# Will this change to a Trainium2 kernel pass its check?

The kernel runs 3 model parts in a row (swinl, vae, smol135) on the 8 cores of one Trainium2 chip. It is written with Tile and Bass and kept as a source tree under src/, which a build step joins into one file. The check builds it, runs it in the instruction-level simulator with the race detector on, and compares the outputs with a reference. The source before the change passes.

## The change

~~~diff
--- a/src/common/consts.py
+++ b/src/common/consts.py
@@ -46,13 +46,14 @@
 def clear(k):
     k.dve.memset(k.t["vecrows1"], 0.0).then_inc(k.sem("consts.clear"), 1)
 def turn(k, part, bank):
-    rows, first = ROWS[part], part * ROWS[0]
+    rows = ROWS[part]
     k.pe.wait_ge(k.sem("consts"), 2)
     k.pe.wait_ge(*landed(k, (L_EARLY, L_LATE)[part]))
-    out = k.bank16[bank][:, :rows]
-    k.pe.transpose(out, k.t[f"vecrows{part}"][:rows, :], k.t["ident"][:rows, :rows]).then_inc(k.sem("vecs"), 1)
+    k.pe.transpose(k.bank16[bank][:, :rows], k.t[f"vecrows{part}"][:rows, :], k.t["ident"][:rows, :rows]).then_inc(k.sem("vecs"), 1)
+def keep(k, part, bank):
+    rows, first = ROWS[part], part * ROWS[0]
     k.dve.wait_ge(k.sem("vecs"), 2 * part + 1)
-    k.dve.tensor_copy(k.t["vecs"][:, first : first + rows], out).then_inc(k.sem("vecs"), 1)
+    k.dve.tensor_copy(k.t["vecs"][:, first : first + rows], k.bank16[bank][:, :rows]).then_inc(k.sem("vecs"), 1)
 def residual_tiles(k):
     k.dve.wait_ge(k.sem("consts"), 2)
     for tile, n in ((k.t["swinl.addA"], 96), (k.t["swinl.addB"], 64)):
--- a/src/schedule.py
+++ b/src/schedule.py
@@ -27,8 +27,8 @@
 def swinl(k):
     consts.make(k)
     consts.turn(k, 0, 7)
+    qkv.prepare(k)
     ln1.run(k)
-    qkv.prepare(k)
     hand.prepare(k)
     prep.constants(k)
     consts.residual_tiles(k)
@@ -37,6 +37,7 @@
     mixx.send(k, "attn.mixed")
     hand.pads(k)
     consts.turn(k, 1, 5)
+    consts.keep(k, 1, 5)
     wo.run(k)
     ln2.statistics(k)
     query.turn_weights(k)
--- a/src/smol135/plan.py
+++ b/src/smol135/plan.py
@@ -15,7 +15,7 @@
         ("smol.w_dn", [2, 576], BF, "conv2", "sffn"),
     ),
     *stack(
-        191424,
+        191808,
         ("smol.mixrows", [576], BF, "start", "sgather"),
         ("smol.parts", [576], F32, "start", "end"),
     ),
--- a/src/swinl/attn.py
+++ b/src/swinl/attn.py
@@ -24,20 +24,22 @@
         k.pe.wait_ge(k.sem("qkv.dve"), (4, 5, 6)[g])
         k.pe.wait_ge(k.sem("qkv.act"), (2, 4, 6)[g])
     pe.warm(k, k.bank[c.B_S[i % RING_S]][:, c.WIN :])
-    first = 288 - 32 * b
-    k.pe.matmul(out, t["flip"], t["swinl.bias"][:, g, first : first + c.WIN], start=True, stop=False)
-    k.pe.matmul(out, t["swinl.qbd"][:, g, b], t["swinl.kT"][:, g], start=False, stop=True).then_inc(k.sem("attn.scores"), 1)
+    bias, first = t["swinl.bias"][:, g], 288 - 32 * b
+    if i % 2:
+        k.pe.matmul(out[:, :64], t["flip"], bias[:, first + 256 : first + 320], start=True, stop=False, skip_group_check=True)
+        k.pe.matmul(out[:, 64:], t["flip"], bias[:, first : first + 256], start=False, stop=False, skip_group_check=True)
+    else:
+        k.pe.matmul(out, t["flip"], bias[:, first : first + 320], start=True, stop=False, skip_group_check=True)
+    keys = t["swinl.kT"][:, g, :320] if i % 2 else t["swinl.kT"][:, g, 64:]
+    k.pe.matmul(out, t["swinl.qbd"][:, g, b], keys, start=False, stop=True, skip_group_check=True).then_inc(k.sem("attn.scores"), 1)
 def turn(k, q):
-    bank, p = k.bank16[c.B_PT[q % RING_T]], k.t["swinl.p"]
+    bank, p = k.bank16[c.B_PT[q % RING_T]], k.t["swinl.p"].rearrange("p (q two) r -> p q (two r)", two=2)
     if q >= RING_T:
         k.pe.wait_ge(k.sem("attn.copy_act" if (q - RING_T) % 5 in ON_ACT else "attn.copy_dve"), copies(q - RING_T, (q - RING_T) % 5 in ON_ACT))
-    for odd in (0, 1):
-        i = 2 * q + odd
-        k.pe.wait_ge(k.sem("attn.scaled"), i + 1)
-        tile = p[:, i % RING_P]
-        for chunk in (0, 1):
-            k.pe.transpose(bank[:, 256 * chunk + 128 * odd : 256 * chunk + 128 * (odd + 1)], tile[:, 128 * chunk : 128 * (chunk + 1)], k.t["ident"])
-        last = k.pe.transpose(bank[64 * odd : 64 * odd + 64, 512:640], tile[:, 256:320], k.t["ident"])
+    k.pe.wait_ge(k.sem("attn.scaled"), 2 * q + 2)
+    for piece in range(5):
+        cols = slice(128 * piece, 128 * (piece + 1))
+        last = k.pe.transpose(bank[:, cols], p[:, q % (RING_P // 2), cols], k.t["ident"])
     last.then_inc(k.sem("attn.turned"), 1)
 def mix(k, g):
     v, pT, bank = k.t["swinl.v"], k.t["swinl.pT"][:, g % 2], k.bank[c.B_MIX[g % 2]]
@@ -56,13 +58,13 @@
             out = bank[32 * j : 32 * j + 32, : c.WIN]
             if step in (0, 2):
                 chunk = step // 2
-                rhs = pT[:, :, 256 * chunk : 256 * (chunk + 1)].rearrange("p q (o h u) -> p q o h u", o=2, h=4)[:, :, :, j]
+                rhs = pT.rearrange("p q (x u) -> p q x u", u=32)[:, :, 4 * chunk + j : 4 * chunk + j + 13 : 12]
                 lhsT = v[:, chunk, head]
                 out = out.rearrange("p (q o u) -> p q o u", q=5, o=2)
             else:
                 odd = step // 2
                 rows = slice(64 * odd, 64 * odd + 64)
-                rhs = pT[rows, :, 512 + 32 * j : 544 + 32 * j]
+                rhs = pT[rows, :, 256 + 32 * j : 288 + 32 * j]
                 lhsT = v[rows, 2, head]
                 out = out.rearrange("p (q o u) -> p q o u", q=5, o=2)[:, :, odd]
             last = k.pe.matmul(out, lhsT, rhs, start=step == 0, stop=step == 3)
@@ -80,6 +82,9 @@
             scores(k, s)
         if s >= LAG and (s - LAG) % 2 and (s - LAG) // 2 < PAIRS:
             q = (s - LAG) // 2
+            if s > c.TILES:
+                k.pe.wait_ge(k.sem("attn.exp"), 28)
+                pe.warm(k, k.bank[c.B_S[0]], 2)
             turn(k, q)
             if q % 5 == 0 and q:
                 mix(k, q // 5 - 1)
--- a/src/swinl/ln1.py
+++ b/src/swinl/ln1.py
@@ -1,4 +1,4 @@
-from src.common import norms
+from src.common import consts, norms, pe
 from src.common.consts import vec
 from src.common.dt import ACT, ALU
 from src.common.stream import landed
@@ -24,12 +24,14 @@
         k.pool.wait_ge(stats, 3 * (i + 1))
         norms.rstd(k, rs[:n, i, 0:1], mv[:n, i, 1:2], t["mhalf"][:n, 0:1], c.EPS, power, 2 * (i + 1))
     for i, n in enumerate(c.ROWS):
+        pe.warm(k, k.bank[c.B_Q], 4 if i == 0 else 2)
         k.pe.wait_ge(normed, i + 1)
         for kt in range(c.KT):
             out = k.bank16[kt][:, 128 * i : 128 * i + n]
             last = k.pe.transpose(out, xn[:n, i, 128 * kt : 128 * (kt + 1)], t["ident"][:n, :n])
             if i == 2:
                 last.then_inc(turned, 1)
+    consts.keep(k, 0, c.B_K)
     k.dve.wait_ge(k.sem("vecs"), 2)
     for kt in range(c.KT):
         src, gain, bias = k.bank16[kt][:, : c.WIN], vec(k, "swinl_g_a", kt), vec(k, "swinl_b_a", kt)
--- a/src/swinl/plan.py
+++ b/src/swinl/plan.py
@@ -16,7 +16,7 @@
         ("swinl.xn", [3, 768], BF, "ln1", "qkv"),
         ("swinl.hT", [6, 320], BF, "ln1", "attn"),
         ("swinl.qbd", [3, 10, 128], BF, "start", "attn"),
-        ("swinl.kT", [3, 320], BF, "qkv", "attn"),
+        ("swinl.kT", [3, 384], BF, "qkv", "attn"),
         ("swinl.v", [3, 384], BF, "qkv", "attn"),
         ("swinl.bias", [3, 608], BF, "start", "attn"),
         ("swinl.p", [6, 320], BF, "attn", "attn"),
@@ -31,7 +31,7 @@
         ("swinl.y0", [2, 768], BF, "down", "end"),
     ),
     *stack(
-        166592,
+        166976,
         ("swinl.mixT", [3, 320], BF, "attn", "wo"),
         ("swinl.mixall", [6, 160], BF, "start", "wo"),
         ("swinl.xr", [2, 768], BF, "start", "wo"),
--- a/src/swinl/qkv.py
+++ b/src/swinl/qkv.py
@@ -39,15 +39,16 @@
     last.then_inc(k.sem("qkv.act" if engine is k.act else "qkv.dve"), 1)
 def k_evacuate(k, g, at):
     k.act.wait_ge(k.sem("qkv.pe"), at)
-    out, src = k.t["swinl.kT"][:, g], k.bank[c.B_K][:, : c.WIN]
-    k.act.activation(out, src, ACT.Identity, bias=vec(k, "swinl_b_k", g)).then_inc(k.sem("qkv.act"), 1)
+    kT, src = k.t["swinl.kT"][:, g], k.bank[c.B_K][:, : c.WIN]
+    k.act.activation(kT[:, 64:], src, ACT.Identity, bias=vec(k, "swinl_b_k", g))
+    k.act.activation(kT[:, :64], src[:, 256:], ACT.Identity, bias=vec(k, "swinl_b_k", g)).then_inc(k.sem("qkv.act"), 1)
 def v_evacuate(k):
     k.dve.wait_ge(*landed(k, c.L_BV))
     for i in range(3):
         k.dve.wait_ge(k.sem("qkv.pe"), 3 + i)
         k.dve.tensor_tensor(k.t["swinl.v"][:, i], k.bank[c.B_V[i]][:, : c.HALF], k.t["swinl.bv"], ALU.add).then_inc(k.sem("qkv.dve"), 1)
 def prepare(k):
-    k.pool.memset(k.t["swinl.qbd"], 0.0).then_inc(k.sem("qkv.clear"), 1)
+    k.dve.memset(k.t["swinl.qbd"], 0.0).then_inc(k.sem("qkv.clear"), 1)
 def first(k):
     pe_ = k.pe
     for kt in range(c.KT):
--- a/src/vae/plan.py
+++ b/src/vae/plan.py
@@ -11,7 +11,7 @@
         ("vae.w_kT", [4, 512], BF, "start", "query"),
     ),
     *stack(
-        173504,
+        173888,
         ("vae.x2T", [8, 384], BF, "start", "vattn"),
         ("vae.x2rows", [8, 512], BF, "start", "vattn"),
         ("vae.all1", [8, 32], F32, "start", "gn1"),
~~~

## Review

The change touches attention scores, transposes, the vecs constants, the qbd clear and several stack offsets. What do the lines of src/swinl/attn.py set for the rings, semaphores and banks of the scores, turn and mix steps?

~~~text
$ cat -n src/swinl/attn.py | sed -n '1,80p'
1	from src.common import pe
2	from src.common.dt import ACT, ALU, AX
3	from src.common.stream import landed
4	from src.swinl import config as c
5	from src.swinl import qkv
6	LAG = 4
7	RING_S, RING_P, RING_T = 3, 6, 3
8	PAIRS = c.TILES // 2
9	ON_ACT = (1, 3)
10	LATER = {2: ("q", 1), 4: ("k", 1), 6: ("q", 2), 8: ("k", 2)}
11	def copies(q, on_act):
12	    mine = [p for p in range(5) if (p in ON_ACT) == on_act]
13	    return len(mine) * (q // 5) + sum(p <= q % 5 for p in mine)
14	def run(k):
15	    pe_program(k)
16	    dve_program(k)
17	    act_program(k)
18	def scores(k, i):
19	    g, b = divmod(i, c.BLOCKS)
20	    t, out = k.t, k.bank[c.B_S[i % RING_S]][:, : c.WIN]
21	    if i >= RING_S:
22	        k.pe.wait_ge(k.sem("attn.exp"), i - RING_S + 1)
23	    if b == 0:
24	        k.pe.wait_ge(k.sem("qkv.dve"), (4, 5, 6)[g])
25	        k.pe.wait_ge(k.sem("qkv.act"), (2, 4, 6)[g])
26	    pe.warm(k, k.bank[c.B_S[i % RING_S]][:, c.WIN :])
27	    first = 288 - 32 * b
28	    k.pe.matmul(out, t["flip"], t["swinl.bias"][:, g, first : first + c.WIN], start=True, stop=False)
29	    k.pe.matmul(out, t["swinl.qbd"][:, g, b], t["swinl.kT"][:, g], start=False, stop=True).then_inc(k.sem("attn.scores"), 1)
30	def turn(k, q):
31	    bank, p = k.bank16[c.B_PT[q % RING_T]], k.t["swinl.p"]
32	    if q >= RING_T:
33	        k.pe.wait_ge(k.sem("attn.copy_act" if (q - RING_T) % 5 in ON_ACT else "attn.copy_dve"), copies(q - RING_T, (q - RING_T) % 5 in ON_ACT))
34	    for odd in (0, 1):
35	        i = 2 * q + odd
36	        k.pe.wait_ge(k.sem("attn.scaled"), i + 1)
37	        tile = p[:, i % RING_P]
38	        for chunk in (0, 1):
39	            k.pe.transpose(bank[:, 256 * chunk + 128 * odd : 256 * chunk + 128 * (odd + 1)], tile[:, 128 * chunk : 128 * (chunk + 1)], k.t["ident"])
40	        last = k.pe.transpose(bank[64 * odd : 64 * odd + 64, 512:640], tile[:, 256:320], k.t["ident"])
41	    last.then_inc(k.sem("attn.turned"), 1)
42	def mix(k, g):
43	    v, pT, bank = k.t["swinl.v"], k.t["swinl.pT"][:, g % 2], k.bank[c.B_MIX[g % 2]]
44	    k.pe.wait_ge(k.sem("attn.copy_act"), copies(5 * g + 4, True))
45	    k.pe.wait_ge(k.sem("attn.copy_dve"), copies(5 * g + 4, False))
46	    if g == 0:
47	        k.pe.wait_ge(k.sem("qkv.act"), 6)
48	        k.pe.wait_ge(k.sem("qkv.dve"), 6)
49	    if g == 2:
50	        k.pe.wait_ge(k.sem("attn.mixed"), 1)
51	    for step in range(4):
52	        if step == 3:
53	            k.pe.wait_ge(k.sem("attn.half"), g + 1)
54	        for j in range(4):
55	            head = slice(128 * g + 32 * j, 128 * g + 32 * j + 32)
56	            out = bank[32 * j : 32 * j + 32, : c.WIN]
57	            if step in (0, 2):
58	                chunk = step // 2
59	                rhs = pT[:, :, 256 * chunk : 256 * (chunk + 1)].rearrange("p q (o h u) -> p q o h u", o=2, h=4)[:, :, :, j]
60	                lhsT = v[:, chunk, head]
61	                out = out.rearrange("p (q o u) -> p q o u", q=5, o=2)
62	            else:
63	                odd = step // 2
64	                rows = slice(64 * odd, 64 * odd + 64)
65	                rhs = pT[rows, :, 512 + 32 * j : 544 + 32 * j]
66	                lhsT = v[rows, 2, head]
67	                out = out.rearrange("p (q o u) -> p q o u", q=5, o=2)[:, :, odd]
68	            last = k.pe.matmul(out, lhsT, rhs, start=step == 0, stop=step == 3)
69	        if step == 1:
70	            last.then_inc(k.sem("attn.half"), 1)
71	    last.then_inc(k.sem("attn.mix"), 1)
72	def pe_program(k):
73	    k.pe.wait_ge(k.sem("consts"), 3)
74	    k.pe.wait_ge(*landed(k, c.L_BIAS))
75	    for s in range(c.TILES + LAG + 2):
76	        if s in LATER:
77	            kind, g = LATER[s]
78	            (qkv.q_matmuls if kind == "q" else qkv.k_matmuls)(k, g)
79	        if s < c.TILES:
80	            scores(k, s)
~~~

Lines 1 to 80 showed the rings (3 score banks, 6 p slots, 3 transpose banks), the old transpose layout and the waits. What follows in src/swinl/attn.py: the end of pe_program, and the DVE and ACT programs that write swinl.p, copy the turned banks and increment attn.exp and attn.scaled?

~~~text
$ cat -n src/swinl/attn.py | sed -n '80,159p'
80	            scores(k, s)
81	        if s >= LAG and (s - LAG) % 2 and (s - LAG) // 2 < PAIRS:
82	            q = (s - LAG) // 2
83	            turn(k, q)
84	            if q % 5 == 0 and q:
85	                mix(k, q // 5 - 1)
86	    mix(k, 2)
87	def dve_program(k):
88	    nmx, total, rin = k.t["swinl.nmx"], k.t["swinl.sum"], k.t["swinl.rin"]
89	    for s in range(c.TILES + LAG + 4):
90	        if s < c.TILES:
91	            k.dve.wait_ge(k.sem("attn.scores"), s + 1)
92	            k.dve.tensor_reduce(nmx[:, s : s + 1], k.bank[c.B_S[s % RING_S]][:, : c.WIN], AX.X, ALU.max, negate=True).then_inc(k.sem("attn.max"), 1)
93	        if s in LATER and LATER[s][0] == "q":
94	            qkv.q_evacuate(k, LATER[s][1], k.dve, 4 + 2 * LATER[s][1])
95	        if s % 2 == 0 and 2 <= s <= c.TILES:
96	            q = s // 2 - 1
97	            k.dve.wait_ge(k.sem("attn.exp"), 2 * q + 2)
98	            k.dve.reciprocal(rin[:, 2 * q : 2 * q + 2], total[:, 2 * q : 2 * q + 2]).then_inc(k.sem("attn.rin"), 1)
99	        if s % 2 and 3 <= s <= c.TILES + 1:
100	            q = (s - 3) // 2
101	            k.dve.wait_ge(k.sem("attn.rin"), q + 1)
102	            for i in (2 * q, 2 * q + 1):
103	                tile = k.t["swinl.p"][:, i % RING_P]
104	                k.dve.tensor_scalar(tile, tile, rin[:, i : i + 1], None, ALU.mult).then_inc(k.sem("attn.scaled"), 1)
105	        q = (s - LAG - 2) // 2
106	        if s % 2 == 0 and 0 <= q < PAIRS and q % 5 not in ON_ACT:
107	            copy(k, q, k.dve)
108	def copy(k, q, engine):
109	    engine.wait_ge(k.sem("attn.turned"), q + 1)
110	    if q >= 10:
111	        engine.wait_ge(k.sem("attn.mix"), 1)
112	    out, in_ = k.t["swinl.pT"][:, q // 5 % 2, q % 5], k.bank16[c.B_PT[q % RING_T]][:, :640]
113	    if engine is k.act:
114	        k.act.copy(out, in_).then_inc(k.sem("attn.copy_act"), 1)
115	    else:
116	        k.dve.tensor_copy(out, in_).then_inc(k.sem("attn.copy_dve"), 1)
117	def act_program(k):
118	    p, nmx, total = k.t["swinl.p"], k.t["swinl.nmx"], k.t["swinl.sum"]
119	    for s in range(c.TILES + LAG + 4):
120	        if s < c.TILES:
121	            k.act.wait_ge(k.sem("attn.max"), s + 1)
122	            if s >= RING_P:
123	                k.act.wait_ge(k.sem("attn.turned"), (s - RING_P) // 2 + 1)
124	            k.act.activation(
125	                p[:, s % RING_P], k.bank[c.B_S[s % RING_S]][:, : c.WIN], ACT.Exp, bias=nmx[:, s : s + 1], accum_out=total[:, s : s + 1],
126	            ).then_inc(k.sem("attn.exp"), 1)
127	        if s in LATER:
128	            kind, g = LATER[s]
129	            if kind == "q":
130	                qkv.q_evacuate(k, g, k.act, 4 + 2 * g)
131	            else:
132	                qkv.k_evacuate(k, g, 5 + 2 * g)
133	        q = (s - LAG - 2) // 2
134	        if s % 2 == 0 and 0 <= q < PAIRS and q % 5 in ON_ACT:
135	            copy(k, q, k.act)
136	        if s % 2 == 0 and q in (6, 11):
137	            mix_copy(k, q // 5 - 1)
138	    mix_copy(k, 2)
139	def mix_copy(k, g):
140	    k.act.wait_ge(k.sem("attn.mix"), g + 1)
141	    k.act.copy(k.t["swinl.mixT"][:, g], k.bank[c.B_MIX[g % 2]][:, : c.WIN]).then_inc(k.sem("attn.mixed"), 1)
~~~

The last lines showed exp writing swinl.p under attn.max and attn.turned, and the copies under attn.turned. Hazards to settle: stack bytes after kT grows, start flags of odd score tiles, bank 7 against B_K and B_Q, the qkv.clear and vecs counts, warm in B_S[0]. What does the plan of swinl place around kT?

~~~text
$ cat -n src/swinl/plan.py | sed -n '1,70p'
1	from src.common.dt import BF, F32
2	from src.common.layout import stack
3	TENSORS = [
4	    *stack(
5	        0,
6	        ("swinl.w_up", [6, 3072], BF, "start", "up"),
7	        ("swinl.w_down", [24, 768], BF, "start", "gn2"),
8	        ("swinl.w_q", [6, 384], BF, "start", "attn"),
9	        ("swinl.w_k", [6, 384], BF, "start", "attn"),
10	        ("swinl.w_v", [6, 384], BF, "start", "qkv"),
11	        ("swinl.w_o", [6, 768], BF, "start", "wo"),
12	    ),
13	    *stack(
14	        121344,
15	        ("swinl.xw", [3, 768], BF, "start", "ln1"),
16	        ("swinl.xn", [3, 768], BF, "ln1", "qkv"),
17	        ("swinl.hT", [6, 320], BF, "ln1", "attn"),
18	        ("swinl.qbd", [3, 10, 128], BF, "start", "attn"),
19	        ("swinl.kT", [3, 320], BF, "qkv", "attn"),
20	        ("swinl.v", [3, 384], BF, "qkv", "attn"),
21	        ("swinl.bias", [3, 608], BF, "start", "attn"),
22	        ("swinl.p", [6, 320], BF, "attn", "attn"),
23	        ("swinl.pT", [2, 5, 640], BF, "attn", "attn"),
24	    ),
25	    *stack(
26	        121344,
27	        ("swinl.x1", [2, 768], F32, "wo", "gn2"),
28	        ("swinl.xn2", [2, 768], BF, "ln2", "up"),
29	        ("swinl.h2T", [6, 160], BF, "ln2", "up"),
30	        ("swinl.hidT", [24, 160], BF, "up", "gn2"),
31	        ("swinl.y0", [2, 768], BF, "down", "end"),
32	    ),
33	    *stack(
34	        166592,
35	        ("swinl.mixT", [3, 320], BF, "attn", "wo"),
36	        ("swinl.mixall", [6, 160], BF, "start", "wo"),
37	        ("swinl.xr", [2, 768], BF, "start", "wo"),
38	    ),
39	    *stack(
40	        195392,
41	        ("swinl.bv", [384], BF, "start", "qkv"),
42	        ("swinl.row_down", [768], BF, "start", "gn2"),
43	        ("swinl.st", [3, 2, 6], F32, "ln1", "ln1"),
44	        ("swinl.mv", [3, 2], F32, "ln1", "ln1"),
45	        ("swinl.rs", [3, 2], F32, "ln1", "ln1"),
46	        ("swinl.nmx", [30], F32, "attn", "attn"),
47	        ("swinl.sum", [30], F32, "attn", "attn"),
48	        ("swinl.rin", [30], F32, "attn", "attn"),
49	        ("swinl.st2", [2, 2, 6], F32, "ln2", "ln2"),
50	        ("swinl.mv2", [2, 2], F32, "ln2", "ln2"),
51	        ("swinl.rs2", [2, 2], F32, "ln2", "ln2"),
52	        ("swinl.bqs", [3], F32, "start", "attn"),
53	        ("ident", [128], BF, "start", "end"),
54	        ("flip", [128], BF, "start", "attn"),
55	        ("swinl.addA", [96], BF, "start", "wo"),
56	        ("swinl.addB", [64], BF, "start", "wo"),
57	        ("ones", [128], BF, "start", "end"),
58	        ("vecrows0", [128], BF, "start", "start"),
59	        ("vecrows1", [128], BF, "start", "wo"),
60	        ("vecs", [128], F32, "start", "end"),
61	        ("mhalf", [8], F32, "start", "end"),
62	        ("warm", [512], BF, "start", "end"),
63	        ("vae.row_o", [512], BF, "start", "vout"),
64	        ("vae.group", [128], F32, "start", "gather"),
65	        ("vae.identf", [128], F32, "start", "vout"),
66	    ),
67	]
~~~

Bank identities are still open: B_K, B_Q, B_S, B_PT, B_MIX and B_V are named by the change or the attention code. Which bank numbers does src/swinl/config.py give them?

~~~text
$ cat -n src/swinl/config.py | sed -n '1,50p'
1	WIN, DIM, HID = 320, 768, 3072
2	KT = DIM // 128
3	HALF = DIM // 2
4	GROUPS, BLOCKS = 3, 10
5	TILES = GROUPS * BLOCKS
6	SCALE, EPS = 0.176776695, 1e-5
7	PART = (96, 64)
8	COLS = (0, 96, 160)
9	HT = HID // 128
10	ROWS = (128, 128, 64)
11	SPAN = 608
12	L_X = ((0, 16), (1, 16), (2, 16))
13	L_Q, L_K, L_V, L_BIAS, L_XR, L_O = (3, 16), (4, 16), (5, 16), (6, 48), (7, 64), (8, 16)
14	L_UP, L_DOWN = ((9, 16), (10, 16), (11, 16)), ((12, 16), (13, 16))
15	L_BV, L_ROWS = (15, 16), (15, 48)
16	B_Q, B_K, B_V = 6, 7, (0, 1, 2)
17	B_S, B_PT, B_MIX = (0, 1, 2), (3, 4, 5), (6, 7)
18	B_WO = ((0, 1), (2, 3))
19	B_LN2 = ((4, 5), (6, 7))
20	B_UP = (0, 1, 2, 3)
21	B_DOWN = ((4, 5), (6, 7))
22	CUTS = ((0, 512), (512, 768))
~~~

B_K is bank 7, B_Q is 6, B_S is 0 to 2. The swinl stack from 121344 in src/swinl/plan.py now ends at 166976, the new base of mixT, and xr ends at 173888. Which tensors follow there in src/vae/plan.py, and where do they end?

~~~text
$ cat -n src/vae/plan.py | sed -n '1,60p'
1	from src.common.dt import BF, F32
2	from src.common.layout import stack
3	TENSORS = [
4	    ("vae.w_c2", 73728, [12, 512], BF, "wo", "conv2"),
5	    *stack(87552, ("vae.w_v", [4, 512], BF, "ln2", "vout"), ("vae.w_o", [4, 512], BF, "ln2", "vout")),
6	    *stack(
7	        96768,
8	        ("vae.w_c1", [12, 512], BF, "start", "conv1"),
9	        ("vae.w_q", [4, 512], BF, "start", "query"),
10	        ("vae.w_k", [4, 512], BF, "start", "ln2"),
11	        ("vae.w_kT", [4, 512], BF, "start", "query"),
12	    ),
13	    *stack(
14	        173504,
15	        ("vae.x2T", [8, 384], BF, "start", "vattn"),
16	        ("vae.x2rows", [8, 512], BF, "start", "vattn"),
17	        ("vae.all1", [8, 32], F32, "start", "gn1"),
18	        ("vae.all2", [8, 24], F32, "start", "gn2"),
19	        ("vae.all3", [8, 56], F32, "start", "query"),
20	    ),
21	    *stack(
22	        143232,
23	        ("vae.xT", [4, 100], BF, "hand", "conv2"),
24	        ("vae.s1", [4, 100], BF, "wo", "conv1"),
25	        ("vae.s2", [4, 98], BF, "wo", "conv2"),
26	        ("vae.mine1", [32], F32, "hand", "conv1"),
27	        ("vae.mine2", [24], F32, "conv1", "conv2"),
28	        ("vae.mine3", [56], F32, "conv2", "vout"),
29	        ("vae.x2q", [4, 112], F32, "conv2", "vout"),
30	        ("vae.x2b", [4, 96], BF, "conv2", "vout"),
31	        ("vae.x2r", [512], BF, "gather", "vout"),
32	        ("vae.hq", [4, 112], BF, "query", "query"),
33	        ("vae.qT", [4, 112], BF, "query", "query"),
34	        ("vae.qkT", [4, 112], BF, "query", "vattn"),
35	        ("vae.p", [768], BF, "vattn", "vattn"),
36	        ("vae.pT", [8, 112], BF, "vattn", "vattn"),
37	        ("vae.mix", [512], BF, "vattn", "vout"),
38	        ("vae.mixT", [4, 112], BF, "vout", "vout"),
39	        ("vae.mvT", [4, 112], BF, "vout", "vout"),
40	        ("vae.y1", [512], BF, "vout", "end"),
41	        ("vae.mv", [3, 4, 2], F32, "gn1", "query"),
42	        ("vae.sq", [3, 4], F32, "gn1", "query"),
43	        ("vae.me", [3, 4, 2], F32, "gn1", "query"),
44	        ("vae.t1", [3, 4], F32, "gn1", "query"),
45	        ("vae.t2", [3, 4], F32, "gn1", "query"),
46	        ("vae.rs", [3, 4], F32, "gn1", "query"),
47	        ("vae.a", [3, 4], F32, "gn1", "vout"),
48	        ("vae.d", [3, 4], F32, "gn1", "vout"),
49	        ("vae.shift", [4], F32, "gn1", "gn2"),
50	        ("vae.mx", [4], F32, "vattn", "vattn"),
51	        ("vae.sm", [4], F32, "vattn", "vattn"),
52	        ("vae.junk", [8], F32, "up", "end"),
53	    ),
54	]
~~~

The change moves the copy of the early vecs into ln1.run and adds warm-ups there. What order of instructions does src/swinl/ln1.py give each engine?

~~~text
$ cat -n src/swinl/ln1.py | sed -n '1,60p'
1	from src.common import norms
2	from src.common.consts import vec
3	from src.common.dt import ACT, ALU
4	from src.common.stream import landed
5	from src.swinl import config as c
6	def run(k):
7	    t = k.t
8	    xw, xn, hT, st, mv, rs = (t[f"swinl.{n}"] for n in ("xw", "xn", "hT", "st", "mv", "rs"))
9	    stats, power, normed = k.sem("ln1.stats"), k.sem("ln1.power"), k.sem("ln1.normed")
10	    turned, on_act, on_dve = k.sem("ln1.turned"), k.sem("ln1.act"), k.sem("ln1.dve")
11	    def dve_normalize(i):
12	        n = c.ROWS[i]
13	        k.dve.wait_ge(power, 2 * (i + 1))
14	        norms.normalize(k, xn[:n, i], xw[:n, i], mv[:n, i, 0:1], rs[:n, i, 0:1]).then_inc(normed, 1)
15	    for i, n in enumerate(c.ROWS):
16	        k.dve.wait_ge(*landed(k, c.L_X[i]))
17	        norms.row_stats(k, st[:n, i], mv[:n, i], [xw[:n, i, 0:384], xw[:n, i, 384:768]], stats)
18	        k.dve.wait_ge(stats, 3 * i + 2)
19	        k.dve.bn_aggr(mv[:n, i], st[:n, i]).then_inc(stats, 1)
20	        if i:
21	            dve_normalize(i - 1)
22	    dve_normalize(2)
23	    for i, n in enumerate(c.ROWS):
24	        k.pool.wait_ge(stats, 3 * (i + 1))
25	        norms.rstd(k, rs[:n, i, 0:1], mv[:n, i, 1:2], t["mhalf"][:n, 0:1], c.EPS, power, 2 * (i + 1))
26	    for i, n in enumerate(c.ROWS):
27	        k.pe.wait_ge(normed, i + 1)
28	        for kt in range(c.KT):
29	            out = k.bank16[kt][:, 128 * i : 128 * i + n]
30	            last = k.pe.transpose(out, xn[:n, i, 128 * kt : 128 * (kt + 1)], t["ident"][:n, :n])
31	            if i == 2:
32	                last.then_inc(turned, 1)
33	    k.dve.wait_ge(k.sem("vecs"), 2)
34	    for kt in range(c.KT):
35	        src, gain, bias = k.bank16[kt][:, : c.WIN], vec(k, "swinl_g_a", kt), vec(k, "swinl_b_a", kt)
36	        if kt % 2 == 0:
37	            k.act.wait_ge(k.sem("vecs"), 2)
38	            k.act.wait_ge(turned, kt + 1)
39	            k.act.activation(hT[:, kt], src, ACT.Identity, bias=bias, scale=gain).then_inc(on_act, 1)
40	        else:
41	            k.dve.wait_ge(turned, kt + 1)
42	            k.dve.tensor_scalar(hT[:, kt], src, gain, bias, ALU.mult, ALU.add).then_inc(on_dve, 1)
~~~

The clear of swinl.qbd moves from the pool engine to DVE in src/swinl/qkv.py. Who waits on qkv.clear there, and on which engines are qbd and kT written?

~~~text
$ cat -n src/swinl/qkv.py | sed -n '1,80p'
1	from src.common import pe
2	from src.common.consts import vec
3	from src.common.dt import ACT, ALU
4	from src.common.stream import landed
5	from src.swinl import config as c
6	def q_matmuls(k, g):
7	    if g:
8	        k.pe.wait_ge(k.sem("qkv.dve"), (0, 1, 5)[g])
9	        k.pe.wait_ge(k.sem("qkv.act"), (0, 1, 3)[g])
10	    out = k.bank[c.B_Q][:, : c.WIN]
11	    w, hT = k.t["swinl.w_q"], k.t["swinl.hT"]
12	    pe.group(k, out, [(w[:, kt, 128 * g : 128 * (g + 1)], hT[:, kt]) for kt in range(c.KT)]).then_inc(k.sem("qkv.pe"), 1)
13	def k_matmuls(k, g):
14	    if g:
15	        k.pe.wait_ge(k.sem("qkv.act"), 2 * g)
16	    out = k.bank[c.B_K][:, : c.WIN]
17	    w, hT = k.t["swinl.w_k"], k.t["swinl.hT"]
18	    pe.group(k, out, [(w[:, kt, 128 * g : 128 * (g + 1)], hT[:, kt]) for kt in range(c.KT)]).then_inc(k.sem("qkv.pe"), 1)
19	def v_matmuls(k):
20	    w, hT = k.t["swinl.w_v"], k.t["swinl.hT"]
21	    k.pe.wait_ge(*landed(k, c.L_V))
22	    for i, n in enumerate(c.ROWS):
23	        rows = slice(128 * i, 128 * i + n)
24	        for half in range(128 // n):
25	            out = k.bank[c.B_V[i]][n * half : n * (half + 1), : c.HALF]
26	            last = pe.group(k, out, [(hT[:, kt, rows], w[:, kt]) for kt in range(c.KT)])
27	        last.then_inc(k.sem("qkv.pe"), 1)
28	def q_evacuate(k, g, engine, at):
29	    engine.wait_ge(k.sem("qkv.pe"), at)
30	    src, dst = k.bank[c.B_Q], k.t["swinl.qbd"]
31	    for j in ((0, 1) if engine is k.act else (2, 3)):
32	        rows = slice(32 * j, 32 * j + 32)
33	        out = dst[rows, g, :, rows]
34	        in_ = src[rows, : c.WIN].rearrange("p (b t) -> p b t", t=32)
35	        if engine is k.act:
36	            last = k.act.activation(out, in_, ACT.Identity, bias=k.t["swinl.bqs"][rows, g : g + 1], scale=c.SCALE)
37	        else:
38	            last = k.dve.tensor_scalar(out, in_, vec(k, "swinl_b_q", g)[rows], c.SCALE, ALU.add, ALU.mult)
39	    last.then_inc(k.sem("qkv.act" if engine is k.act else "qkv.dve"), 1)
40	def k_evacuate(k, g, at):
41	    k.act.wait_ge(k.sem("qkv.pe"), at)
42	    out, src = k.t["swinl.kT"][:, g], k.bank[c.B_K][:, : c.WIN]
43	    k.act.activation(out, src, ACT.Identity, bias=vec(k, "swinl_b_k", g)).then_inc(k.sem("qkv.act"), 1)
44	def v_evacuate(k):
45	    k.dve.wait_ge(*landed(k, c.L_BV))
46	    for i in range(3):
47	        k.dve.wait_ge(k.sem("qkv.pe"), 3 + i)
48	        k.dve.tensor_tensor(k.t["swinl.v"][:, i], k.bank[c.B_V[i]][:, : c.HALF], k.t["swinl.bv"], ALU.add).then_inc(k.sem("qkv.dve"), 1)
49	def prepare(k):
50	    k.pool.memset(k.t["swinl.qbd"], 0.0).then_inc(k.sem("qkv.clear"), 1)
51	def first(k):
52	    pe_ = k.pe
53	    for kt in range(c.KT):
54	        pe_.wait_ge(k.sem("ln1.dve" if kt % 2 else "ln1.act"), kt // 2 + 1)
55	    pe_.wait_ge(*landed(k, c.L_Q))
56	    q_matmuls(k, 0)
57	    pe_.wait_ge(*landed(k, c.L_K))
58	    k_matmuls(k, 0)
59	    v_matmuls(k)
60	    k.dve.tensor_scalar(k.t["swinl.bqs"], vec(k, "swinl_b_q", 0, 3), c.SCALE, None, ALU.mult).then_inc(k.sem("qkv.bqs"), 1)
61	    k.dve.wait_ge(k.sem("qkv.clear"), 1)
62	    k.act.wait_ge(k.sem("qkv.clear"), 1)
63	    k.act.wait_ge(k.sem("qkv.bqs"), 1)
64	    q_evacuate(k, 0, k.act, 1)
65	    k_evacuate(k, 0, 2)
66	    q_evacuate(k, 0, k.dve, 1)
67	    v_evacuate(k)
~~~

The order of the calls is changed in src/schedule.py for swinl. What is the whole order of preparation, attention and the later stages there?

~~~text
$ cat -n src/schedule.py | sed -n '1,75p'
1	from concourse import mybir
2	from src.common import consts, exchange, stream
3	from src.common.ctx import Ctx
4	from src.common.dt import ACT, BF
5	from src.smol135 import ffn, mix, prep, scores
6	from src.smol135 import loads as smol_loads
7	from src.smol135 import qkv as smol_qkv
8	from src.swinl import attn, down, ln1, ln2, mixx, out, qkv, up, wo
9	from src.swinl import loads as swinl_loads
10	from src.vae import attend, conv, hand, query, vout
11	from src.vae import loads as vae_loads
12	def load(k):
13	    stream.issue(k, [*consts.loads(k, 0), *swinl_loads.value_bias(k)], k.act)
14	    swinl_loads.inputs(k)
15	    stream.issue(k, swinl_loads.attention(k))
16	    swinl_loads.own_rows(k)
17	    consts.clear(k)
18	    small = [*consts.loads(k, 1), *swinl_loads.rows(k), *vae_loads.rows(k)]
19	    k.sp.wait_ge(k.sem("consts.clear"), 1)
20	    for i, one in enumerate(swinl_loads.mlp(k)):
21	        stream.issue(k, [one, *small[6 * i : 6 * i + 6]])
22	    stream.issue(k, vae_loads.all_of(k))
23	    stream.issue(k, smol_loads.cache(k, "k"))
24	    stream.issue(k, smol_loads.attention(k, (k.sem("gn2.in"), 16)))
25	    stream.issue(k, smol_loads.cache(k, "v", (k.sem("x2r.in"), 16)))
26	    stream.issue(k, smol_loads.mlp(k))
27	def swinl(k):
28	    consts.make(k)
29	    consts.turn(k, 0, 7)
30	    ln1.run(k)
31	    qkv.prepare(k)
32	    hand.prepare(k)
33	    prep.constants(k)
34	    consts.residual_tiles(k)
35	    qkv.first(k)
36	    attn.run(k)
37	    mixx.send(k, "attn.mixed")
38	    hand.pads(k)
39	    consts.turn(k, 1, 5)
40	    wo.run(k)
41	    ln2.statistics(k)
42	    query.turn_weights(k)
43	    ln2.turn(k)
44	    up.run(k)
45	    conv.preload(k, ACT.Silu)
46	    down.matmuls(k, 0, 0, 0, 24)
47	    down.evacuate(k, 0, 0)
48	def vae(k, stage0, stage1):
49	    down.matmuls(k, 0, 1, 0, 8)
50	    hand.transposes(k)
51	    hand.exchange_edges(k)
52	    down.matmuls(k, 0, 1, 8, 24)
53	    down.evacuate(k, 0, 1)
54	    hand.edges(k)
55	    out.send(k, stage0, 0)
56	    down.matmuls(k, 1, 0, 0, 12)
57	    conv.first_norm(k)
58	    down.matmuls(k, 1, 0, 12, 18)
59	    conv.first(k)
60	    conv.exchange_stats(k)
61	    down.matmuls(k, 1, 0, 18, 24)
62	    down.evacuate(k, 1, 0)
63	    down.matmuls(k, 1, 1, 0, 24)
64	    down.evacuate(k, 1, 1)
65	    conv.second_norm(k)
66	    out.send(k, stage0, 1)
67	    conv.second(k)
68	    conv.residual(k)
69	    prep.rotation(k)
70	    for chunk in range(9):
71	        prep.turn_keys(k, chunk, chunk % 2, (k.sem("x2.dve"), 3))
72	    query.rows_of_x2(k)
73	    query.norm(k)
74	    query.project(k)
75	    attend.run(k)
~~~

The plans show ends that match the new bases: all3 ends at 191808 and smol.parts at 195264, below 195392. Bank 7 holds the early vectors until keep. The odd score tile relies on start=False over columns 64 to 319; which pages of docs explain start, accumulation and zero regions?

~~~text
$ grep -rnE 'start=|zero region|zero_region|pending|accumulat' docs
(library or docs, not printed)
~~~

hand.prepare and hand.pads run around attention, and the wider kT (142080 to 144384) overlaps the vae stack from 143232. Which tensors does src/vae/hand.py write, on which engine and behind which wait?

~~~text
$ cat -n src/vae/hand.py | sed -n '1,60p'
1	from src.common import exchange
2	from src.common.dt import ALU, BF
3	from src.vae import config as c
4	def prepare(k):
5	    t, pool, steps = k.t, k.pool, k.sem("vae.consts")
6	    from_ = k.sem("vae.consts.steps")
7	    pool.memset(t["vae.identf"], 0.0).then_inc(from_, 1)
8	    pool.wait_ge(from_, 1)
9	    pool.affine_select(t["vae.identf"], t["vae.identf"], [[-1, 128]], ALU.not_equal, 1.0, base=0, channel_multiplier=1).then_inc(steps, 1)
10	    g = t["vae.group"].rearrange("p (b w) -> p b w", w=16)
11	    pool.memset(t["vae.group"], 1.0 / 16).then_inc(from_, 1)
12	    pool.wait_ge(from_, 2)
13	    pool.affine_select(g, g, [[-16, 8], [0, 16]], ALU.is_ge, 0.0, base=0, channel_multiplier=1).then_inc(from_, 1)
14	    pool.wait_ge(from_, 3)
15	    pool.affine_select(g, g, [[16, 8], [0, 16]], ALU.is_ge, 0.0, base=15, channel_multiplier=-1).then_inc(steps, 1)
16	def pads(k):
17	    t, pool, steps = k.t, k.pool, k.sem("vae.consts")
18	    pool.wait_ge(k.sem("attn.mixed"), 3)
19	    pool.memset(t["vae.s1"], 0.0).then_inc(steps, 1)
20	    pool.memset(t["vae.s2"], 0.0).then_inc(steps, 1)
21	def transposes(k):
22	    k.pe.wait_ge(k.sem("down.y0"), 1)
23	    bank, y0 = k.bank16[c.B_HAND], k.t["swinl.y0"]
24	    for kt in range(c.KT):
25	        last = k.pe.transpose(bank[:, c.OWN * kt : c.OWN * (kt + 1)], y0[: c.OWN, 0, 128 * kt : 128 * (kt + 1)], k.t["ident"][: c.OWN, : c.OWN])
26	    last.then_inc(k.sem("hand.pe"), 1)
27	def exchange_edges(k):
28	    t, s = k.t, k.sem("hand.dve")
29	    xT, mine = t["vae.xT"], t["vae.mine1"]
30	    own = xT[:, :, c.HALO : c.HALO + c.OWN]
31	    edges = mine[:, c.STATS :].bitcast(BF).rearrange("p (s k e) -> p s k e", s=2, k=c.KT)
32	    k.dve.wait_ge(k.sem("hand.pe"), 1)
33	    k.dve.tensor_copy(own, k.bank16[c.B_HAND][:, : c.KT * c.OWN].rearrange("p (k n) -> p k n", k=c.KT)).then_inc(s, 1)
34	    k.dve.wait_ge(s, 1)
35	    for kt in range(c.KT):
36	        k.dve.bn_stats(mine[:, 6 * kt : 6 * kt + 6], own[:, kt]).then_inc(s, 1)
37	    k.dve.tensor_copy(edges[:, 0], own[:, :, : c.HALO]).then_inc(s, 1)
38	    k.dve.tensor_copy(edges[:, 1], own[:, :, c.OWN - c.HALO :]).then_inc(s, 1)
39	    k.pool.wait_ge(s, 7)
40	    exchange.gather(k, t["vae.all1"], mine, k.sem("hand.in"), k.sem("sent"))
41	def edges(k):
42	    xT, every = k.t["vae.xT"], k.t["vae.all1"][:, :, c.STATS :].bitcast(BF).rearrange("p r (s k e) -> p r s k e", s=2, k=c.KT)
43	    k.pool.wait_ge(k.sem("hand.in"), 16)
44	    for _, rank in exchange.arms(k.pool):
45	        left, right = (rank - 1, 1) if rank else (rank, 0), (rank + 1, 0) if rank < 7 else (rank, 1)
46	        k.pool.tensor_copy(xT[:, :, : c.HALO], every[:, left[0], left[1]]).then_inc(k.sem("hand.edges"), 1)
47	        k.pool.tensor_copy(xT[:, :, c.HALO + c.OWN :], every[:, right[0], right[1]]).then_inc(k.sem("hand.edges"), 1)
~~~

The matches for start point to docs/trainium-docs/memories/02-psum.md, line 13, and docs/trainium-docs/engines/06-advanced-details.md, lines 153 to 159: start clears write marks over the zero region, and unmarked columns are then overwritten. Does line 13 and its surroundings allow a start=False matmul beside a start=True one in the same bank?

~~~text
$ cat -n docs/trainium-docs/memories/02-psum.md | sed -n '8,75p'
(library or docs, not printed)
~~~

The page docs/trainium-docs/memories/02-psum.md, lines 13 and 14, states that start clears marks over the whole bank for the written quadrants and that start=False then overwrites unmarked columns. Still open: stepped slicing, and the simulator's own group check. Does the check accept the changed kernel?

## Verdict

1. Memory: kT grows from 1920 to 2304 bytes. From 121344, 4608+4608+3840+7680+2304+2304+3648+3840+12800 bytes end at 166976, the new mixT base; xr ends at 173888, all3 at 191808, smol.parts at 195264, below 195392. kT reaches 144384, over vae.s1; hand.pads waits attn.mixed 3, after mix(2).
2. Odd scores: start over columns 0 to 63 clears the bank's marks, so start=False overwrites columns 64 to 319 and the key product accumulates (02-psum.md). Bias and keys are both ordered 256 to 319, then 0 to 255.
3. Transposes: pieces 0, 1 are even keys, 3, 4 odd keys 0 to 255, piece 2 both tails on rows 0 and 64. Slices j, j+12 and 4+j, 16+j match mix. attn.scaled 2q+2 covers the pair.
4. vecs: in ln1.run, keep reads bank 7 on DVE, the warm-ups use bank 6 and the transposes banks 0 to 5. k_matmuls follows ln1.act and ln1.dve, behind vecs 2.
5. qbd: DVE clears it without a wait; qkv.clear still guards ACT and DVE.
6. Tail warm-ups: attn.exp 28 means tile 27 left bank 0; exp 27 needs turn 10, issued earlier on PE.
7. Weightiest risk is step 2, likely sound. Open: stepped slices and the simulator's group check.

Forecast: passes.

## The check

~~~text
tile_stack_swinl_vae_smol135.py: 42 modules, 1882 lines
Relative error of output 0 in the simulator: 4.070e-03
Relative error of output 1 in the simulator: 4.718e-03
Relative error of output 2 in the simulator: 5.830e-03
1 passed
~~~

## What the pass rests on

The check passed with relative errors of 4.070e-03, 4.718e-03 and 5.830e-03. The tail warm-ups in src/swinl/attn.py write bank 0 behind a wait that the change adds. Does lowering the count of their wait from 28 to 27 let the PE overwrite bank 0 under tile 27?

The wait attn.exp 28 keeps the warm-up matmuls at s = 31 off bank 0 until the ACT exp of tile 27 has read it, since 27 % 3 = 0. Before that step scores(29) waited on 29 - 3 + 1 = 27, and turn(12) waited on attn.scaled 26, which DVE increments after its reduce of tile 27. With 27 the DVE read stays ordered, but nothing orders the ACT read of tile 27 before the PE write, so a data race between PE and ACT on bank 0 should be reported.

~~~diff
--- a/src/swinl/attn.py
+++ b/src/swinl/attn.py
@@ -83,7 +83,7 @@
         if s >= LAG and (s - LAG) % 2 and (s - LAG) // 2 < PAIRS:
             q = (s - LAG) // 2
             if s > c.TILES:
-                k.pe.wait_ge(k.sem("attn.exp"), 28)
+                k.pe.wait_ge(k.sem("attn.exp"), 27)
                 pe.warm(k, k.bank[c.B_S[0]], 2)
             turn(k, q)
             if q % 5 == 0 and q:
~~~

Data race: the race detector should raise RaceCondition between the warm-up matmul of pe.warm (src/common/pe.py line 9) writing bank 0 and the ACT exp of tile 27 reading it.

~~~text
tile_stack_swinl_vae_smol135.py: 42 modules, 1882 lines
E   concourse.bass_interp.WorkerRaceCondition: Worker process crashed during simulation: 1 (exit code 1), 2 (exit code 1), 3 (exit code 1), 4 (exit code 1), 5 (exit code 1), 6 (exit code 1), 7 (exit code 1), 8 (exit code 1)
E   Worker 1 raised bass_rust.PsumBankConflict: PSUM bank conflict (core 0): PE WRITE(bank0) and the earlier Activation READ(bank0) both use PSUM bank 0, partitions 0-31, and nothing orders them: the earlier instruction is Activation instruction #53 and engine PE is only synchronized with Activation instructions through #52. Two engines may not access one 2048-byte PSUM bank within the same 32-partition quadrant at the same time, reads included and whether or not their bytes overlap (here partitions 0-127 on Activation and 0-127 on PE): the bank is one single-ported RAM per partition and the hardware does not arbitrate. On trn2 the NEFF runs to completion and NRT reports TRAINIUM_NC_ERROR_TYPE_PSUM_COLLISION (NRT_EXEC_COMPLETED_WITH_ERR, code 1004), a colliding read can return corrupted data and a colliding Activation or DVE write is mostly dropped; measured for every pairing of a PE write, an Activation read or write and a DVE read or write in one block, clean across quadrants and across banks. Order the two with a semaphore wait, or put them on different banks. (neuron-cc's schedul
E   Prior Instruction I-4745 : ACT Activation wait:S[attn_turned]>=11 out=[dt.bfloat16@timed_kernel/swinl_p_107_set+960:[[1920, 128], [1, 320]], dt.float32@timed_kernel/swinl_sum_123_set+27:[[30, 128], [1, 1]]] in=[dt.float32@bank0_set:[[512, 128], [1, 320]], dt.float32@timed_kernel/swinl_nmx_122_set+27:[[30, 128], [1, 1]], 1, 0] func=ActivationFunctionType.Exp  update:S[attn_exp]++1 layer=timed_kernel
E   Current Instruction I-4445 :  PE Matmult wait:S[attn_exp]>=27 out=[dt.float32@bank0_set:[[512, 128], [1, 512]]] in=[dt.bfloat16@timed_kernel/warm_138_set:[[512, 128], [1, 512]], dt.bfloat16@timed_kernel/ident_129_set:[[128, 128], [1, 128]]] start_tensor_calc=True stop_tensor_calc=True tile_size=(128, 128) tile_position=(0, 0)  layer=timed_kernel
E   Prior READ AP: PhysicalAccessPattern(ap=[[512, 128], [1, 320]], offset=0, dtype=dt.float32, dynamic_ap_info=None, memref='bank0', memsetref='bank0_set', shape_register=None, bass_ap=None)
E   Current WRITE AP: PhysicalAccessPattern(ap=[[512, 128], [1, 512]], offset=0, dtype=dt.float32, dynamic_ap_info=None, memref='bank0', memsetref='bank0_set', shape_register=None, bass_ap=None)
E   Prior Instruction Traceback:
E     File "test_sim_stack_swinl_vae_smol135.py", line 1161, in test_tile_stack_swinl_vae_smol135
E       _rtest()
E     File "test_sim_stack_swinl_vae_smol135.py", line 867, in test_tile_stack_swinl_vae_smol135
E       _ret = tile_stack_swinl_vae_smol135_kernel(tc, ins, outs)
E     File "src/main.py:16, in tile_stack_swinl_vae_smol135_kernel
E       schedule__run(tc, ins, outs)
E     File "src/schedule.py:117, in schedule__run
E       schedule__swinl(k)
E     File "src/schedule.py:36, in schedule__swinl
E       swinl_attn__run(k)
E     File "src/swinl/attn.py:17, in swinl_attn__run
E       swinl_attn__act_program(k)
E     File "src/swinl/attn.py:129, in swinl_attn__act_program
E       k.act.activation(
E   Current Instruction Traceback:
E     File "test_sim_stack_swinl_vae_smol135.py", line 1161, in test_tile_stack_swinl_vae_smol135
E       _rtest()
E     File "test_sim_stack_swinl_vae_smol135.py", line 867, in test_tile_stack_swinl_vae_smol135
E       _ret = tile_stack_swinl_vae_smol135_kernel(tc, ins, outs)
E     File "src/main.py:16, in tile_stack_swinl_vae_smol135_kernel
E       schedule__run(tc, ins, outs)
E     File "src/schedule.py:117, in schedule__run
E       schedule__swinl(k)
E     File "src/schedule.py:36, in schedule__swinl
E       swinl_attn__run(k)
E     File "src/swinl/attn.py:15, in swinl_attn__run
E       swinl_attn__pe_program(k)
E     File "src/swinl/attn.py:87, in swinl_attn__pe_program
E       common_pe__warm(k, k.bank[swinl_config__B_S[0]], 2)
E     File "src/common/pe.py:9, in common_pe__warm
E       k.pe.matmul(out, k.t["ident"], k.t["warm"][:, :n], start=True, stop=True, skip_group_check=True)
E   (The other workers' errors are in this exception's `raised`, and on stderr.)
1 failed
~~~

## Why

The changed kernel passed. In src/swinl/attn.py, its new tail warm-up matmuls write bank 0, which score tile 27 was the last to use (27 % 3 = 0). PE first waits for attn.exp 28, which ACT reaches with the exp of tile 27. With 27 instead, the check failed: worker 1 raised PsumBankConflict, inside WorkerRaceCondition, because PE's write to bank 0 was not ordered after that exp's read. This run bears out that wait alone; the start flags of odd tiles, the new transpose layout and the moved stack bases were not tried separately.

In these runs, PE's reuse of a score bank held where its wait on attn.exp counted the exp of the last score tile there, and failed where the tail wait's count stopped one short.

Read before the verdict: src/swinl/attn.py:1-80, src/swinl/attn.py:80-159, src/swinl/plan.py:1-70, src/swinl/config.py:1-50, src/vae/plan.py:1-60, src/swinl/ln1.py:1-60, src/swinl/qkv.py:1-80, src/schedule.py:1-75, src/vae/hand.py:1-60, docs/trainium-docs/memories/02-psum.md:8-75.
